# Will this change to a Trainium2 kernel pass its check?

The kernel runs 3 model parts in a row (ditl, mixerb, mamba370) on the 8 cores of one Trainium2 chip. It is written with Tile and Bass and kept as a source tree under src/, which a build step joins into one file. The check builds it, runs it in the instruction-level simulator with the race detector on, and compares the outputs with a reference. The source before the change passes.

## The change

~~~diff
--- a/src/common/memory_map.py
+++ b/src/common/memory_map.py
@@ -124,14 +124,17 @@
 _put("rst2", [128, 32], F32, "msum", "msum")
 _put("tmp2", [128, 8, 32], F32, "msum", "msum")
 _put("y2", [128, 8, 32], BF16, "msum", "end")
-_put("y2_rows", [128, 2, 1024], BF16, "end", "end", at=BUFFERS["w_o"][0])
+for _n in ("00", "01", "10", "11"):
+    _put("y2_rows" + _n, [128, 512], BF16, "end", "end", at=BUFFERS["w_o"][0] if _n == "00" else None)
 _put("mod_all_a", [128, 8, 16], F32, "boot", "end", at=166_400)
 _put("mod_all_b", [128, 8, 32], F32, "boot", "end")
 for _h in "ba":
     _put("mix_all_" + _h, [128, 8, 32], BF16, "boot", "end")
     _put("h2_all_" + _h, [128, 8, 8, 32], BF16, "boot", "end")
     _put("part_all_" + _h, [128, 8, 8, 32], BF16, "boot", "end")
-    _put("y0_all_" + _h, [128, 8, 8, 32], BF16, "boot", "end")
+_put("y0_all_a", [128, 8, 8, 32], BF16, "boot", "end")
+_put("y0_all_b", [128, 8, 6, 32], BF16, "boot", "end")
+_put("y0_rest_b", [128, 8, 2, 32], BF16, "boot", "end")
 _put("stat_all", [1, 2, 8, 32], F32, "boot", "end")
 _put("rms_all", [1, 1, 8, 32], F32, "boot", "end")
 _put("partm_all", [128, 8, 6, 32], BF16, "boot", "end")
--- a/src/common/mlp.py
+++ b/src/common/mlp.py
@@ -18,26 +18,26 @@
         last = max(m for m in range(len(made)) if banks[m] // 2 == pair)
         sec.free(made[last], prog.banks.pair(pair))
     return made
-def down_parts(prog, sec, w, hid, part, made, banks, whole=None, free=()):
+def down_parts(prog, sec, w, hid, part, made, groups, whole=None, free=()):
     nc, pe, act, dve = prog.nc, prog.pe, prog.act, prog.dve
-    tiles, last = part.shape[2], hid.shape[1] - 1
+    last = hid.shape[1] - 1
     for m in range(last + 1):
         pe.after(made[m] if made else None)
-        for i in range(tiles // 2):
+        for i, (bank, tiles) in enumerate(groups):
             if m == 0 and i < len(free):
                 pe.after(free[i])
-            out = prog.banks.f32(banks[i])
-            for ft in (2 * i, 2 * i + 1):
-                inst = nc.tensor.matmul(out[:, ft % 2 * N : (ft % 2 + 1) * N], w[:, m, ft * 128 : (ft + 1) * 128], hid[:, m, :],
-                                        start=m == 0 and ft % 2 == 0, stop=m == last, skip_group_check=True)
+            out = prog.banks.f32(bank)
+            for k, ft in enumerate(tiles):
+                inst = nc.tensor.matmul(out[:, k * N : (k + 1) * N], w[:, m, ft * 128 : (ft + 1) * 128], hid[:, m, :],
+                                        start=m == 0 and k == 0, stop=m == last, skip_group_check=True)
             if m < last:
                 continue
             ready = pe.up(inst)
-            src = out[:, 0 : 2 * N].rearrange("p (f r t) -> p f r t", f=2, r=8)
-            dst = part[:, :, 2 * i : 2 * i + 2, :].rearrange("p r f t -> p f r t")
+            src = out[:, 0 : len(tiles) * N].rearrange("p (f r t) -> p f r t", f=len(tiles), r=8)
+            dst = part[:, :, tiles[0] : tiles[-1] + 1, :].rearrange("p r f t -> p f r t")
             lane = (dve, act)[i % 2]
             lane.after(ready)
             lane.up(nc.vector.tensor_copy(dst, src) if lane is dve else nc.scalar.copy(dst, src))
-            sec.hold(lane, prog.banks.pair(banks[i] // 2), whole or part)
+            sec.hold(lane, prog.banks.pair(bank // 2), whole or part)
     sec.hold(pe, w, hid)
 
--- a/src/common/names.py
+++ b/src/common/names.py
@@ -3,7 +3,7 @@
     "mix_b": "mix_all_b", "mix_a": "mix_all_a",
     "h2_b": "h2_all_b", "h2_a": "h2_all_a",
     "part_b": "part_all_b", "part_a": "part_all_a",
-    "y0_b": "y0_all_b", "y0_a": "y0_all_a",
+    "y0_b": "y0_all_b", "y0_rest": "y0_rest_b", "y0_a": "y0_all_a",
     "stat0": "stat_all", "partm0": "partm_all", "x2": "x2_all",
     "stat1": "stat_all", "partm1": "partm_all", "y1": "y1_all",
     "rms": "rms_all", "partu": "partu_all", "y2": "h2_all_a",
--- a/src/common/store.py
+++ b/src/common/store.py
@@ -1,21 +1,29 @@
-def turn_tile(prog, bank, every, j, tiles):
-    for ft in range(tiles):
+def turn_tile(prog, bank, parts, j):
+    for i, (every, ft) in enumerate((p, ft) for p in parts for ft in range(p.shape[2])):
         for q in range(4):
-            inst = prog.nc.tensor.transpose(bank[32 * q : 32 * q + 32, ft * 128 : (ft + 1) * 128], every[:, 4 * j + q, ft, :], prog.sb("ident")[:])
+            inst = prog.nc.tensor.transpose(bank[32 * q : 32 * q + 32, i * 128 : (i + 1) * 128], every[:, 4 * j + q, ft, :], prog.sb("ident")[:])
     return inst
-def turn_rows(prog, sec, every, tiles, rows, banks, lanes):
+def turn_rows(prog, sec, parts, rows, banks, lanes):
     nc, pe = prog.nc, prog.pe
-    copied = []
+    width = rows.shape[2]
     for j in range(2):
         bank = prog.banks.b16(banks[j])
-        m = pe.up(turn_tile(prog, bank, every, j, tiles))
-        lane, src = lanes[j], bank[:, 0 : tiles * 128]
+        m = pe.up(turn_tile(prog, bank, parts, j))
+        lane, src = lanes[j], bank[:, 0:width]
         lane.after(m)
         m = lane.up(nc.vector.tensor_copy(rows[:, j, :], src) if lane is prog.dve else nc.scalar.copy(rows[:, j, :], src))
         sec.free(m, rows, prog.banks.pair(banks[j] // 2))
-        copied.append(m)
-    sec.hold(pe, every, prog.sb("ident"))
-    return copied
+    sec.hold(pe, prog.sb("ident"), *parts)
+def turn_columns(prog, sec, every, j, half, rows, bank, lane):
+    nc, pe, out = prog.nc, prog.pe, prog.banks.b16(bank)
+    for ft in range(4):
+        for q in range(4):
+            inst = nc.tensor.transpose(out[32 * q : 32 * q + 32, ft * 128 : (ft + 1) * 128], every[:, 4 * j + q, 4 * half + ft, :], prog.sb("ident")[:])
+    m = pe.up(inst)
+    sec.free(m, every, prog.sb("ident"))
+    lane.after(m)
+    m = lane.up(nc.vector.tensor_copy(rows[:], out[:, 0:512]) if lane is prog.dve else nc.scalar.copy(rows[:], out[:, 0:512]))
+    sec.free(m, rows, prog.banks.pair(bank // 2))
 def rows_out(prog, out, first, rows):
     dst = out[first : first + 256, :].rearrange("(j p) f -> p j f", p=128)
     prog.nc.sync.dma_start(out=dst, in_=rows[:])
--- a/src/ditl/attention.py
+++ b/src/ditl/attention.py
@@ -1,4 +1,3 @@
-from src.common import warm
 from src.common.softmax import exponentials, row_max
 from src.ditl import mix, mod, own, qkv
 UNITS = [(qt, head) for qt in (2, 3, 0, 1) for head in (0, 1)]
@@ -11,7 +10,7 @@
     st, ident = sb("stat2"), sb("ident")
     exp, turned, copied, valued = {}, {}, {}, {}
     with prog.section("attention") as sec:
-        sec.hold(pe, sb("qT"), sb("kT"), sb("val"), ident, sb("zeros"))
+        sec.hold(pe, sb("qT"), sb("kT"), sb("val"), ident)
         sec.hold(dve, st)
         mixed = mix.Mixer(prog, sec, UNITS)
         for u in range(DEPTH):
@@ -46,7 +45,6 @@
     rows = slice(64 * head, 64 * head + 64)
     scores, neg_max = prog.banks.f32(S_BANKS[u % 3]), st[:, NEG_MAX + u : NEG_MAX + u + 1]
     pe.after(exp.get(u - 3))
-    warm.fill(prog, scores, 1 if u < DEPTH else 2)
     m = pe.up(nc.tensor.matmul(scores, sb("qT")[rows, qt * 128 : (qt + 1) * 128], sb("kT")[rows, :], start=True, stop=True))
     m = row_max(prog, scores, neg_max, m)
     act.after(turned.get(u - 4))
--- a/src/ditl/ffn.py
+++ b/src/ditl/ffn.py
@@ -4,13 +4,13 @@
 from src.common.elementwise import along
 from src.ditl.config import B_UP, FT, OWN
 ALU = mybir.AluOpType
-UP_BANKS, DOWN_BANKS = (0, 1, 2, 3), (4, 5, 6, 7)
+UP_BANKS, DOWN = (0, 1, 2, 3), ((4, (0, 1)), (5, (2, 3)), (6, (4, 5)), (7, (6, 7)))
 def up(prog, half):
     sb, h2, hid = prog.sb, prog.sb("h2_all_" + half), prog.sb("hid_" + half)
     with prog.section("ffn_up_" + half) as sec:
         tables.load(prog, "gelu")
         if half == "b":
-            warm.keep(prog, sec, DOWN_BANKS[0], 10)
+            warm.keep(prog, sec, DOWN[0][0], 10)
         up_gelu(prog, sec, sb("w_up"), [h2[:, :, ft, :] for ft in range(FT)], hid, sb("col_a")[:, B_UP : B_UP + 4], UP_BANKS)
         if half == "a":
             tables.load(prog, "exp")
@@ -20,7 +20,7 @@
     nc, sb, pool = prog.nc, prog.sb, prog.pool
     hid, x1 = sb("hid_" + half), sb("x1_" + half)
     with prog.section("ffn_down_" + half) as sec:
-        down_parts(prog, sec, sb("w_dn"), hid, sb("part_" + half), None, DOWN_BANKS)
+        down_parts(prog, sec, sb("w_dn"), hid, sb("part_" + half), None, DOWN)
         m = pool.up(nc.gpsimd.tensor_tensor(x1[:], x1[:], along(sb("gated")[:, 1, :], OWN), ALU.add))
         sec.free(m, x1, sb("gated"))
 
--- a/src/ditl/output.py
+++ b/src/ditl/output.py
@@ -1,9 +1,9 @@
 from src.common.store import rows_out, turn_rows
-from src.ditl.config import FT
 BANKS = (6, 7)
 def store(prog, half):
     rows = prog.sb("y0_rows_" + half)
     with prog.section("y0_rows_" + half) as sec:
-        turn_rows(prog, sec, prog.sb("y0_all_" + half), FT, rows, BANKS, (prog.act, prog.dve))
+        parts = [prog.sb(n) for n in (("y0_all_b", "y0_rest_b") if half == "b" else ("y0_all_a",))]
+        turn_rows(prog, sec, parts, rows, BANKS, (prog.act, prog.dve))
     rows_out(prog, prog.outs[0], 256 if half == "b" else 0, rows)
 
--- a/src/mamba370/config.py
+++ b/src/mamba370/config.py
@@ -13,7 +13,7 @@
 U_BANKS = (3, 4, 5, 6)
 GATE_BANK = 7
 CONV_BANKS = (0, 1, 4, 5)
-RUN_BANK, DECAY_BANKS, LINK_BANK, TURN_BANK, MIX_BANKS = 1, (2, 3), 6, 4, (0, 1)
-OUT_BANKS, SS_BANK, SUM_BANK = (2, 3, 5, 7), 6, 2
+RUN_BANK, DECAY_BANKS, LINK_BANK, TURN_BANK, MIX_BANKS = 6, (2, 3), 6, 4, (0, 1)
+OUT, SS_BANK, SUM_BANK = ((2, (0, 1)), (3, (2, 3)), (5, (4, 5)), (7, (6, 7))), 6, 2
 WARM_BANK = 4
 
--- a/src/mamba370/decay.py
+++ b/src/mamba370/decay.py
@@ -1,34 +1,31 @@
 from concourse import mybir
 from src.mamba370.config import A_LOG, DECAY_BANKS, DT_BANK, DT_BIAS, HEADS, RUN_BANK
 ALU, ACTF = mybir.AluOpType, mybir.ActivationFunctionType
-def dt(prog, sec, ready):
+def exponent(prog, sec, *ready):
     nc, sb, act, dve = prog.nc, prog.sb, prog.act, prog.dve
-    pre, low, dts, a, parts, rate = (sb(n) for n in ("dt_pre", "dt_low", "dt", "a", "a_parts", "rate"))
-    src, heads = prog.banks.f32(DT_BANK), sb("heads")
-    rated = act.up(nc.scalar.activation(rate[:], heads[:, A_LOG : A_LOG + HEADS], ACTF.Exp))
+    pre, low, src, heads = sb("dt_pre"), sb("dt_low"), prog.banks.f32(DT_BANK), sb("heads")
+    act.up(nc.scalar.activation(sb("rate")[:], heads[:, A_LOG : A_LOG + HEADS], ACTF.Exp))
     dve.after(*ready)
     for j in range(2):
         m = dve.up(nc.vector.scalar_tensor_tensor(pre[:, j, :], src[:, j * HEADS : (j + 1) * HEADS], sb("tok")[:, j : j + 1],
                                                   heads[:, DT_BIAS : DT_BIAS + HEADS], ALU.mult, ALU.add))
-    read = m
     dve.after(m)
-    m = dve.up(nc.vector.tensor_scalar(low[:], pre[:], -1.0, None, ALU.mult))
-    dve.after(m)
+    dve.after(dve.up(nc.vector.tensor_scalar(low[:], pre[:], -1.0, None, ALU.mult)))
     m = dve.up(nc.vector.tensor_tensor(low[:], low[:], pre[:], ALU.min))
     act.after(m)
     act.after(act.up(nc.scalar.activation(low[:], low[:], ACTF.Exp)))
-    m = act.up(nc.scalar.activation(low[:], low[:], ACTF.Ln, bias=1.0))
-    dve.after(m)
-    m_dt = dve.up(nc.vector.scalar_tensor_tensor(dts[:], pre[:], 0.0, low[:], ALU.max, ALU.add))
-    dve.after(m_dt, rated)
-    m = dve.up(nc.vector.scalar_tensor_tensor(a[:], dts[:], -1.0, rate[:].unsqueeze(1).to_broadcast([128, 2, HEADS]), ALU.mult, ALU.mult))
-    dve.after(m)
-    m = dve.up(nc.vector.tensor_copy(parts[:, 0], a[:]))
-    dve.after(m)
-    m = dve.up(nc.vector.tensor_tensor(parts[:, 1], a[:], parts[:, 0], ALU.subtract))
     sec.hold(act, heads)
     sec.hold(dve, heads)
-    return m_dt, m, read
+    return act.up(nc.scalar.activation(low[:], low[:], ACTF.Ln, bias=1.0))
+def dt(prog, softplus):
+    nc, sb, dve = prog.nc, prog.sb, prog.dve
+    dts, a, parts = sb("dt"), sb("a"), sb("a_parts")
+    dve.after(softplus)
+    m_dt = dve.up(nc.vector.scalar_tensor_tensor(dts[:], sb("dt_pre")[:], 0.0, sb("dt_low")[:], ALU.max, ALU.add))
+    dve.after(m_dt)
+    dve.after(dve.up(nc.vector.scalar_tensor_tensor(a[:], dts[:], -1.0, sb("rate")[:].unsqueeze(1).to_broadcast([128, 2, HEADS]), ALU.mult, ALU.mult)))
+    dve.after(dve.up(nc.vector.tensor_copy(parts[:, 0], a[:])))
+    return m_dt, dve.up(nc.vector.tensor_tensor(parts[:, 1], a[:], parts[:, 0], ALU.subtract))
 def runs(prog, sec, ready, bank_free):
     nc, sb, pe, dve = prog.nc, prog.sb, prog.pe, prog.dve
     parts, step, out = sb("a_parts"), sb("steps"), prog.banks.f32(RUN_BANK)
--- a/src/mamba370/layer.py
+++ b/src/mamba370/layer.py
@@ -8,20 +8,24 @@
         warm.keep(prog, sec, GATE_BANK, 20)
         m_rst, m_tok = norm.roots(prog, sec)
         m_dt = proj.dt(prog, sec)
-        u = {tile: proj.u_tile(prog, tile) for tile in (GET, PUT, VAL, VAL + 1)}
+        u = {GET: proj.u_tile(prog, GET), PUT: proj.u_tile(prog, PUT)}
+        softplus = decay.exponent(prog, sec, m_dt, m_tok)
+        tables.load(prog, "silu")
+        ub = {GET: proj.scale_u(prog, GET, u[GET], m_rst), PUT: proj.scale_u(prog, PUT, u[PUT])}
+        silu = {}
+        for tile, other in ((GET, VAL), (PUT, VAL + 1)):
+            u[other] = proj.u_tile(prog, other)
+            silu[tile] = conv.silu(prog, tile, conv.convolve(prog, tile, (ub[tile], m_rst)))
         gates = proj.gates(prog)
-        m_dt, m_parts, dt_read = decay.dt(prog, sec, (m_dt, m_tok))
-        tables.load(prog, "silu")
-        ub = {GET: proj.scale_u(prog, GET, u[GET], m_rst)}
-        m_neg = decay.runs(prog, sec, m_parts, m_tok)
-        ub |= {tile: proj.scale_u(prog, tile, u[tile]) for tile in (PUT, VAL, VAL + 1)}
+        m_dt, m_parts = decay.dt(prog, softplus)
+        ub |= {tile: proj.scale_u(prog, tile, u[tile]) for tile in (VAL, VAL + 1)}
+        for tile in (VAL, VAL + 1):
+            silu[tile] = conv.silu(prog, tile, conv.convolve(prog, tile, (ub[tile],)))
+        m_neg = decay.runs(prog, sec, m_parts, ub[VAL + 1])
         gu = proj.scale_gates(prog, gates)
-        free = {GET: m_rst, PUT: m_neg, VAL: ub[PUT], VAL + 1: ub[VAL]}
-        silu = {}
-        for tile in (GET, PUT, VAL, VAL + 1):
-            silu[tile] = conv.silu(prog, tile, conv.convolve(prog, tile, (ub[tile], free[tile])))
+        dt_read = softplus
         spread = [decay.spread(prog, sec, 0, dt_read), decay.spread(prog, sec, 1, ub[GET])]
-        linked = mixing.link(prog, sec, silu[GET], silu[PUT], ub[VAL + 1])
+        linked = mixing.link(prog, sec, silu[GET], silu[PUT], m_neg)
         m_vdt = mixing.values(prog, sec, m_dt, silu[VAL], silu[VAL + 1])
         mixing.skips(prog)
         m_sg = conv.silu_gates(prog, gu)
--- a/src/mamba370/out.py
+++ b/src/mamba370/out.py
@@ -4,13 +4,13 @@
 from src.common.mlp import down_parts
 from src.common.norms import inverse_root
 from src.common.partials import add_up
-from src.mamba370.config import EPS, FT, OUT_BANKS, OWN, SS_BANK, SUM_BANK, T, WARM_BANK
+from src.mamba370.config import EPS, FT, OUT, OWN, SS_BANK, SUM_BANK, T, WARM_BANK
 ALU = mybir.AluOpType
 CHANNELS = 2048
 def parts(prog, sec, gated, squares):
     nc, sb, pe, act = prog.nc, prog.sb, prog.pe, prog.act
     part, ss = sb("partu"), prog.banks.f32(SS_BANK)[:, 0:T]
-    down_parts(prog, sec, sb("w_om"), sb("m2g"), part[:, :, 0:FT, :], gated, OUT_BANKS, part)
+    down_parts(prog, sec, sb("w_om"), sb("m2g"), part[:, :, 0:FT, :], gated, OUT, part)
     pe.after(squares[-1])
     for i in range(2):
         inst = nc.tensor.matmul(ss, sb("ones")[:], sb("sqm")[:, i, :], start=i == 0, stop=i == 1)
--- a/src/mamba370/output.py
+++ b/src/mamba370/output.py
@@ -1,9 +1,12 @@
-from src.common.store import rows_out, turn_rows
-from src.mamba370.config import FT
-BANKS = (0, 7)
+from src.common.store import turn_columns
+BANKS = ((0, 3), (5, 7))
 def store(prog):
-    rows = prog.sb("y2_rows")
-    with prog.section("y2_rows") as sec:
-        turn_rows(prog, sec, prog.sb("h2_all_a"), FT, rows, BANKS, (prog.act, prog.dve))
-    rows_out(prog, prog.outs[2], 0, rows)
+    every = prog.sb("h2_all_a")
+    for j in range(2):
+        for half in range(2):
+            rows = prog.sb(f"y2_rows{j}{half}")
+            with prog.section(f"y2_rows{j}{half}") as sec:
+                turn_columns(prog, sec, every, j, half, rows, BANKS[j][half], (prog.dve, prog.act)[half])
+            queue = (prog.nc.sync, prog.nc.scalar)[half]
+            queue.dma_start(out=prog.outs[2][j * 128 : (j + 1) * 128, half * 512 : (half + 1) * 512], in_=rows[:])
 
--- a/src/mixerb/channel_mix.py
+++ b/src/mixerb/channel_mix.py
@@ -1,12 +1,12 @@
 from src.common import tables
 from src.common.mlp import down_parts, up_gelu
-from src.mixerb.config import B_UP, DOWN_BANKS, FT, UP_BANKS
+from src.mixerb.config import B_UP, DOWN, FT, UP_BANKS
 def run(prog, sec, block, ready, copied):
     sb = prog.sb
     hc, hid = sb("hc"), sb("hidm")
     bias = sb("col_b")[:, B_UP[block] : B_UP[block] + 3]
     made = up_gelu(prog, sec, sb(f"cu{block}"), [hc[:, ft, :] for ft in range(FT)], hid, bias, UP_BANKS, ready, (None, None, copied[0]))
-    down_parts(prog, sec, sb(f"cd{block}"), hid, sb(f"partm{block}"), made, DOWN_BANKS, free=(copied[0], copied[1]))
+    down_parts(prog, sec, sb(f"cd{block}"), hid, sb(f"partm{block}"), made, DOWN, free=(copied[0], copied[1], None, made[0]))
     tables.load(prog, "exp")
     sec.hold(prog.pe, hc)
     sec.hold(prog.act, sb("col_b"), hid)
--- a/src/mixerb/config.py
+++ b/src/mixerb/config.py
@@ -11,5 +11,6 @@
 ENTER_BANKS = (0, 3)
 WARM_ROWS = 0
 WARM_BANK = 4
-UP_BANKS, DOWN_BANKS, SUM_BANK = (4, 5, 6), (7, 0, 1), 2
+UP_BANKS, SUM_BANK = (4, 5, 6), 2
+DOWN = ((7, (0, 1)), (0, (2, 3)), (1, (4,)), (4, (5,)))
 
--- a/src/mixerb/output.py
+++ b/src/mixerb/output.py
@@ -1,8 +1,8 @@
 from src.common.store import rows_out, turn_rows
-from src.mixerb.config import FT, ROW_BANKS
+from src.mixerb.config import ROW_BANKS
 def store(prog):
     rows = prog.sb("y1_rows")
     with prog.section("y1_rows") as sec:
-        turn_rows(prog, sec, prog.sb("y1_all"), FT, rows, ROW_BANKS, (prog.act, prog.dve))
+        turn_rows(prog, sec, [prog.sb("y1_all")], rows, ROW_BANKS, (prog.act, prog.dve))
     rows_out(prog, prog.outs[1], 0, rows)
 
--- a/src/mixerb/rows.py
+++ b/src/mixerb/rows.py
@@ -9,11 +9,11 @@
     nc, sb, pe, act, dve = prog.nc, prog.sb, prog.pe, prog.act, prog.dve
     st, h, xn, gain = sb("row_stats"), sb("ht"), sb("xn"), sb(f"g_t{block}")
     tables.load(prog, "gelu")
-    warm.keep(prog, sec, WARM_ROWS, 16 if block else 6)
+    if block:
+        warm.keep(prog, sec, WARM_ROWS, 16)
     counted = columns(prog, sec)
     x = [prog.banks.b16(b)[:, 0:D] for b in ROW_BANKS]
-    turned = [pe.up(turn_tile(prog, prog.banks.b16(ROW_BANKS[j]), every, j, FT)) for j in range(2)]
-    warm.keep(prog, sec, WARM_ROWS, 5)
+    turned = [pe.up(turn_tile(prog, prog.banks.b16(ROW_BANKS[j]), [every], j)) for j in range(2)]
     dve.after(counted)
     shifted = dve.up(nc.vector.scalar_tensor_tensor(st[:, SHIFT : SHIFT + 2], st[:, MEAN : MEAN + 2], -1.0, st[:, RSTD : RSTD + 2], ALU.mult, ALU.mult))
     dve.after(turned[0])
--- a/src/mixerb/token_mix.py
+++ b/src/mixerb/token_mix.py
@@ -13,17 +13,16 @@
         for n in range(2):
             b = B_T[block] + n * HALF
             nc.tensor.matmul(banks.wide(m, HALF)[:, n, :], w1[:, block, m * 128 : (m + 1) * 128], line[0:1, b : b + HALF], start=True, stop=False)
-    for j in range(2):
-        pe.after(ready[j])
-        for m in range(3):
+    for m in range(3):
+        for j in range(2):
+            pe.after(ready[j] if m == 0 else None)
             for n in range(2):
                 inst = nc.tensor.matmul(banks.wide(m, HALF)[:, n, :], tu[:, j, m * 128 : (m + 1) * 128], h[:, j, n * HALF : (n + 1) * HALF],
                                         start=False, stop=j == 1)
-            if j:
-                act.after(pe.up(inst))
-                b = B_TU[block] + m
-                made.append(act.up(nc.scalar.activation(u[:, m, :].rearrange("p (n f) -> p n f", n=2), banks.wide(m, HALF), ACTF.Gelu_apprx_tanh,
-                                                        bias=sb("col_b")[:, b : b + 1])))
+        act.after(pe.up(inst))
+        b = B_TU[block] + m
+        made.append(act.up(nc.scalar.activation(u[:, m, :].rearrange("p (n f) -> p n f", n=2), banks.wide(m, HALF), ACTF.Gelu_apprx_tanh,
+                                                bias=sb("col_b")[:, b : b + 1])))
     tables.load(prog, "exp")
     sec.hold(act, sb("col_b"), u)
     parts = [(j, n, banks.wide(X1_PAIRS[j], HALF)[:, n, :]) for j in range(2) for n in range(2)]
--- a/src/schedule.py
+++ b/src/schedule.py
@@ -56,23 +56,24 @@
     for half in "ba":
         proj.project(prog, half)
         exchange.gather("h2_" + half, sb("h2_" + half))
-    prog.stream.run("loads_block0", mixerb_loads.block(prog, 0), after=sb("h2_all_a"))
+    consts.columns(prog, "b", 7)
     ffn.up(prog, "b")
     ffn.down(prog, "b")
     exchange.scatter("part_b", sb("part_b"))
+    prog.stream.run("loads_block0", mixerb_loads.block(prog, 0), after=sb("part_all_b"))
     ffn.up(prog, "a")
     finish.finish(prog, "b")
-    exchange.gather("y0_b", sb("y0_b"))
+    exchange.gather("y0_b", sb("y0_b")[:, 0:6, :])
     enter.stats(prog, 0, sb("y0_b"))
     exchange.gather_rows("stat0", sb("stat_row"))
+    token_mix.sums_of_up(prog, 0)
     ffn.down(prog, "a")
     exchange.let_pass("y0_all_b")
+    exchange.gather("y0_rest", sb("y0_b")[:, 6:8, :])
     exchange.scatter("part_a", sb("part_a"))
 def mixer(prog):
     sb, exchange = prog.sb, prog.exchange
     load_later(prog)
-    consts.columns(prog, "b", 7)
-    token_mix.sums_of_up(prog, 0)
     block.run(prog, 0, sb("y0_all_b"))
     exchange.scatter("partm0", sb("partm0"))
     finish.finish(prog, "a")
~~~

## Review

The diff moves RUN_BANK from 1 to 6 while LINK_BANK stays 6, and reorders decay.runs in src/mamba370/layer.py. What does the rest of decay.py do with RUN_BANK: who writes it, who reads it, and what releases it?

~~~text
$ cat -n src/mamba370/decay.py | sed -n '1,75p'
1	from concourse import mybir
2	from src.mamba370.config import A_LOG, DECAY_BANKS, DT_BANK, DT_BIAS, HEADS, RUN_BANK
3	ALU, ACTF = mybir.AluOpType, mybir.ActivationFunctionType
4	def dt(prog, sec, ready):
5	    nc, sb, act, dve = prog.nc, prog.sb, prog.act, prog.dve
6	    pre, low, dts, a, parts, rate = (sb(n) for n in ("dt_pre", "dt_low", "dt", "a", "a_parts", "rate"))
7	    src, heads = prog.banks.f32(DT_BANK), sb("heads")
8	    rated = act.up(nc.scalar.activation(rate[:], heads[:, A_LOG : A_LOG + HEADS], ACTF.Exp))
9	    dve.after(*ready)
10	    for j in range(2):
11	        m = dve.up(nc.vector.scalar_tensor_tensor(pre[:, j, :], src[:, j * HEADS : (j + 1) * HEADS], sb("tok")[:, j : j + 1],
12	                                                  heads[:, DT_BIAS : DT_BIAS + HEADS], ALU.mult, ALU.add))
13	    read = m
14	    dve.after(m)
15	    m = dve.up(nc.vector.tensor_scalar(low[:], pre[:], -1.0, None, ALU.mult))
16	    dve.after(m)
17	    m = dve.up(nc.vector.tensor_tensor(low[:], low[:], pre[:], ALU.min))
18	    act.after(m)
19	    act.after(act.up(nc.scalar.activation(low[:], low[:], ACTF.Exp)))
20	    m = act.up(nc.scalar.activation(low[:], low[:], ACTF.Ln, bias=1.0))
21	    dve.after(m)
22	    m_dt = dve.up(nc.vector.scalar_tensor_tensor(dts[:], pre[:], 0.0, low[:], ALU.max, ALU.add))
23	    dve.after(m_dt, rated)
24	    m = dve.up(nc.vector.scalar_tensor_tensor(a[:], dts[:], -1.0, rate[:].unsqueeze(1).to_broadcast([128, 2, HEADS]), ALU.mult, ALU.mult))
25	    dve.after(m)
26	    m = dve.up(nc.vector.tensor_copy(parts[:, 0], a[:]))
27	    dve.after(m)
28	    m = dve.up(nc.vector.tensor_tensor(parts[:, 1], a[:], parts[:, 0], ALU.subtract))
29	    sec.hold(act, heads)
30	    sec.hold(dve, heads)
31	    return m_dt, m, read
32	def runs(prog, sec, ready, bank_free):
33	    nc, sb, pe, dve = prog.nc, prog.sb, prog.pe, prog.dve
34	    parts, step, out = sb("a_parts"), sb("steps"), prog.banks.f32(RUN_BANK)
35	    tri, ones = step[:, 0:128], step[:, 128:256]
36	    pe.after(ready, bank_free)
37	    for j, terms in enumerate((((tri, 0),), ((ones, 0), (tri, 1)))):
38	        n = 0
39	        for mat, tile in terms:
40	            for p in range(2):
41	                inst = nc.tensor.matmul(out[:, j * HEADS : (j + 1) * HEADS], mat, parts[:, p, tile, :], start=n == 0, stop=n == 2 * len(terms) - 1)
42	                n += 1
43	    m = pe.up(inst)
44	    sec.hold(pe, parts, step)
45	    dve.after(m)
46	    return dve.up(nc.vector.tensor_scalar(sb("neg_run")[:].rearrange("p j h -> p (j h)"), out[:, 0 : 2 * HEADS], -1.0, None, ALU.mult))
47	def spread(prog, sec, head, bank_free):
48	    nc, sb, pe = prog.nc, prog.sb, prog.pe
49	    parts, step, out = sb("a_parts"), sb("steps"), prog.banks.f32(DECAY_BANKS[head % 2])
50	    tri2 = step[:, 0:128].unsqueeze(1).to_broadcast([128, 2, 128])
51	    pe.after(bank_free)
52	    nc.tensor.matmul(out[:, 0:384], sb("ident")[:], sb("mask3")[:], start=True, stop=False)
53	    for p in range(2):
54	        nc.tensor.matmul(out[:, 0:384], parts[:, p, 0, head : head + 1].to_broadcast([128, 128]), step[:], start=False, stop=False)
55	        inst = nc.tensor.matmul(out[:, 128:384].rearrange("p (b t) -> p b t", b=2), parts[:, p, 1, head : head + 1].to_broadcast([128, 128]), tri2,
56	                                start=False, stop=p == 1)
57	    sec.hold(pe, sb("mask3"), sb("ident"))
58	    return pe.up(inst)
59	def fade(prog, head, *ready):
60	    nc, sb, act = prog.nc, prog.sb, prog.act
61	    src, out, neg = prog.banks.f32(DECAY_BANKS[head % 2]), sb("fade"), sb("neg_run")
62	    act.after(*ready)
63	    for j, cols in enumerate((slice(0, 256), slice(256, 384))):
64	        m = act.up(nc.scalar.activation(out[:, head, cols], src[:, cols], ACTF.Exp, bias=neg[:, j, head : head + 1]))
65	    return m
~~~

In src/mamba370/decay.py runs waits on its two marks before writing RUN_BANK, and lines 45-46 wait for the matmul and read the bank on DVE. Diff line linked = mixing.link(..., m_neg) now shares bank 6. Which waits do link and its neighbours make, and on which banks?

~~~text
$ cat -n src/mamba370/mixing.py | sed -n '1,75p'
1	from concourse import mybir
2	from src.common.elementwise import along
3	from src.mamba370.config import GET, HEADS, LINK_BANK, MIX_BANKS, PUT, T, TURN_BANK, VAL
4	ALU, ACTF = mybir.AluOpType, mybir.ActivationFunctionType
5	def link(prog, sec, *ready):
6	    nc, sb, pe, dve = prog.nc, prog.sb, prog.pe, prog.dve
7	    uc, out = sb("uc"), prog.banks.f32(LINK_BANK)
8	    pe.after(*ready)
9	    nc.tensor.matmul(out[:, 0:T], uc[:, PUT, 0:128], uc[:, GET, :], start=True, stop=True)
10	    m = pe.up(nc.tensor.matmul(out[:, T : T + 128], uc[:, PUT, 128:256], uc[:, GET, 128:256], start=True, stop=True))
11	    dve.after(m)
12	    return dve.up(nc.vector.tensor_copy(sb("link")[:], out[:, 0:384]))
13	def values(prog, sec, m_dt, *ready):
14	    nc, sb, pe, dve = prog.nc, prog.sb, prog.pe, prog.dve
15	    uc, bank = sb("uc"), prog.banks.b16(TURN_BANK)
16	    pe.after(*ready)
17	    for j in range(2):
18	        for i in range(2):
19	            inst = nc.tensor.transpose(bank[:, j * 256 + i * 128 : j * 256 + (i + 1) * 128], uc[:, VAL + i, j * 128 : (j + 1) * 128], sb("ident")[:])
20	    m = pe.up(inst)
21	    dve.after(m, m_dt)
22	    for j in range(2):
23	        src = bank[:, j * 256 : (j + 1) * 256].rearrange("p (h e) -> p h e", h=HEADS)
24	        dst = sb("vdt")[:, j, :].rearrange("p (h e) -> p h e", h=HEADS)
25	        m = dve.up(nc.vector.tensor_tensor(dst, src, along(sb("dt")[:, j, :], 64), ALU.mult))
26	    return m
27	def weights(prog, head, *ready):
28	    nc, sb, dve = prog.nc, prog.sb, prog.dve
29	    dve.after(*ready)
30	    return dve.up(nc.vector.tensor_tensor(sb("lf")[:, head, :], sb("fade")[:, head, :], sb("link")[:], ALU.mult))
31	def skips(prog):
32	    nc, sb = prog.nc, prog.sb
33	    for i in range(2):
34	        nc.tensor.matmul(prog.banks.f32(MIX_BANKS[i])[:, 0:T], sb("diag")[:, 16 + i, :], sb("uc")[:, VAL + i, :], start=True, stop=True)
35	def heads(prog, i, *ready):
36	    nc, sb, pe = prog.nc, prog.sb, prog.pe
37	    out, vdt, lf = prog.banks.f32(MIX_BANKS[i]), sb("vdt"), sb("lf")
38	    pe.after(*ready)
39	    for h in (2 * i, 2 * i + 1):
40	        rows = slice(64 * (h % 2), 64 * (h % 2) + 64)
41	        nc.tensor.matmul(out[rows, 0:T], vdt[:, 0, h * 64 : (h + 1) * 64], lf[:, h, 0:T], start=False, stop=False, skip_group_check=True)
42	        inst = nc.tensor.matmul(out[rows, 128:T], vdt[:, 1, h * 64 : (h + 1) * 64], lf[:, h, T:384], start=False, stop=True, skip_group_check=True)
43	    return pe.up(inst)
44	def gate(prog, i, g_o, *ready):
45	    nc, sb, act, dve = prog.nc, prog.sb, prog.act, prog.dve
46	    m2 = sb("m2")
47	    dve.after(*ready)
48	    m = dve.up(nc.vector.tensor_tensor(m2[:, i, :], prog.banks.f32(MIX_BANKS[i])[:, 0:T], sb("sg")[:, i, :], ALU.mult))
49	    act.after(m)
50	    squared = act.up(nc.scalar.activation(sb("sqm")[:, i, :], m2[:, i, :], ACTF.Square))
51	    dve.after(m)
52	    return dve.up(nc.vector.tensor_scalar(sb("m2g")[:, i, :], m2[:, i, :], g_o, None, ALU.mult)), squared
~~~

The diff's layer.py hunk reorders projection, scaling and convolution. What is the full order of the old layer and what follows the hunk?

~~~text
$ cat -n src/mamba370/layer.py | sed -n '1,60p'
1	from src.common import tables, warm
2	from src.mamba370 import conv, decay, mixing, norm, out, proj
3	from src.mamba370.config import GATE_BANK, GET, G_O, HEADS, PUT, VAL
4	def run(prog):
5	    sb = prog.sb
6	    act, dve = prog.act, prog.dve
7	    with prog.section("mamba") as sec:
8	        warm.keep(prog, sec, GATE_BANK, 20)
9	        m_rst, m_tok = norm.roots(prog, sec)
10	        m_dt = proj.dt(prog, sec)
11	        u = {tile: proj.u_tile(prog, tile) for tile in (GET, PUT, VAL, VAL + 1)}
12	        gates = proj.gates(prog)
13	        m_dt, m_parts, dt_read = decay.dt(prog, sec, (m_dt, m_tok))
14	        tables.load(prog, "silu")
15	        ub = {GET: proj.scale_u(prog, GET, u[GET], m_rst)}
16	        m_neg = decay.runs(prog, sec, m_parts, m_tok)
17	        ub |= {tile: proj.scale_u(prog, tile, u[tile]) for tile in (PUT, VAL, VAL + 1)}
18	        gu = proj.scale_gates(prog, gates)
19	        free = {GET: m_rst, PUT: m_neg, VAL: ub[PUT], VAL + 1: ub[VAL]}
20	        silu = {}
21	        for tile in (GET, PUT, VAL, VAL + 1):
22	            silu[tile] = conv.silu(prog, tile, conv.convolve(prog, tile, (ub[tile], free[tile])))
23	        spread = [decay.spread(prog, sec, 0, dt_read), decay.spread(prog, sec, 1, ub[GET])]
24	        linked = mixing.link(prog, sec, silu[GET], silu[PUT], ub[VAL + 1])
25	        m_vdt = mixing.values(prog, sec, m_dt, silu[VAL], silu[VAL + 1])
26	        mixing.skips(prog)
27	        m_sg = conv.silu_gates(prog, gu)
28	        tables.load(prog, "exp")
29	        fades = [decay.fade(prog, h, spread[h], m_neg) for h in (0, 1)]
30	        for h in (2, 3):
31	            spread.append(decay.spread(prog, sec, h, fades[h - 2]))
32	            fades.append(decay.fade(prog, h, spread[h]))
33	        lf = [mixing.weights(prog, h, fades[h], linked) for h in range(HEADS)]
34	        prog.pe.after(gu)
35	        warm.keep(prog, sec, GATE_BANK, 4)
36	        gated, squares = [], []
37	        for i in range(2):
38	            m = mixing.heads(prog, i, lf[2 * i + 1], m_vdt)
39	            g, s = mixing.gate(prog, i, sb("col_b")[:, G_O + i : G_O + i + 1], m, m_sg)
40	            gated.append(g)
41	            squares.append(s)
42	        out.parts(prog, sec, gated, squares)
43	        tables.load(prog, "exp")
44	        work = [sb(n) for n in ("rst", "tok", "ub", "gu", "uc", "sg", "dt_pre", "dt_low", "dt", "a", "a_parts", "rate", "neg_run",
45	                                "fade", "link", "lf", "vdt", "m2", "m2g", "sqm", "diag", "col_b", "ident")]
46	        for lane in prog.lanes:
47	            sec.hold(lane, *work)
48	        for lane in (act, dve):
49	            sec.hold(lane, *prog.banks.pairs)
~~~

The same hunk calls proj.u_tile, proj.scale_u, proj.gates and proj.scale_gates in a new order. Which banks do these functions write and read, on which engines, and behind which waits?

~~~text
$ cat -n src/mamba370/proj.py | sed -n '1,80p'
1	from concourse import mybir
2	from src.common.elementwise import across
3	from src.mamba370.config import DT_BANK, GATE_BANK, HEADS, KT, T, U_BANKS, W_DT, W_GATE, W_U
4	ALU = mybir.AluOpType
5	def dt(prog, sec):
6	    nc, sb, pe = prog.nc, prog.sb, prog.pe
7	    y, w, out = sb("y1_all"), sb("w_in"), prog.banks.f32(DT_BANK)
8	    for j in range(2):
9	        for q in range(4):
10	            for ft in range(KT):
11	                inst = nc.tensor.matmul(out[32 * q : 32 * q + 32, j * HEADS : (j + 1) * HEADS], y[:, 4 * j + q, ft, :], w[:, ft, W_DT : W_DT + HEADS],
12	                                        start=ft == 0, stop=ft == KT - 1)
13	    sec.hold(pe, y, w)
14	    return pe.up(inst)
15	def channels(prog, out, first):
16	    nc, pe, y, w = prog.nc, prog.pe, prog.sb("y1_all"), prog.sb("w_in")
17	    for ft in range(KT):
18	        inst = nc.tensor.matmul(out, w[:, ft, first : first + 128], y[:, :, ft, :], start=ft == 0, stop=ft == KT - 1)
19	    return pe.up(inst)
20	def u_tile(prog, tile):
21	    return channels(prog, prog.banks.f32(U_BANKS[tile])[:, 0:T], W_U[tile])
22	def gates(prog):
23	    out = prog.banks.f32(GATE_BANK)
24	    for i in range(2):
25	        m = channels(prog, out[:, i * T : (i + 1) * T], W_GATE + 128 * i)
26	    return m
27	def scale_u(prog, tile, *ready):
28	    nc, sb, dve = prog.nc, prog.sb, prog.dve
29	    dve.after(*ready)
30	    return dve.up(nc.vector.tensor_tensor(sb("ub")[:, tile, 3 : 3 + T], prog.banks.f32(U_BANKS[tile])[:, 0:T], sb("rst")[:], ALU.mult))
31	def scale_gates(prog, *ready):
32	    nc, sb, dve = prog.nc, prog.sb, prog.dve
33	    dve.after(*ready)
34	    src = prog.banks.f32(GATE_BANK)[:, 0 : 2 * T].rearrange("p (i t) -> p i t", i=2)
35	    return dve.up(nc.vector.tensor_tensor(sb("gu")[:], src, across(sb("rst")[:], 2), ALU.mult))
~~~

The hunk passes conv.convolve a tuple (ub, m_rst) or (ub,) instead of (ub, free). What does convolve wait on, and which bank of CONV_BANKS (0, 1, 4, 5) does each tile overwrite?

~~~text
$ cat -n src/mamba370/conv.py | sed -n '1,60p'
1	from concourse import mybir
2	from src.mamba370.config import CONV_BANKS, T
3	ACTF = mybir.ActivationFunctionType
4	def convolve(prog, tile, ready):
5	    nc, sb, pe = prog.nc, prog.sb, prog.pe
6	    out = prog.banks.f32(CONV_BANKS[tile])[:, 0:T]
7	    pe.after(*ready)
8	    for tap in range(4):
9	        inst = nc.tensor.matmul(out, sb("diag")[:, 4 * tile + tap, :], sb("ub")[:, tile, tap : tap + T], start=tap == 0, stop=tap == 3)
10	    return pe.up(inst)
11	def silu(prog, tile, ready):
12	    nc, sb, act = prog.nc, prog.sb, prog.act
13	    act.after(ready)
14	    return act.up(nc.scalar.activation(sb("uc")[:, tile, :], prog.banks.f32(CONV_BANKS[tile])[:, 0:T], ACTF.Silu))
15	def silu_gates(prog, ready):
16	    nc, sb, act = prog.nc, prog.sb, prog.act
17	    act.after(ready)
18	    return act.up(nc.scalar.activation(sb("sg")[:].rearrange("p i t -> p (i t)"), sb("gu")[:].rearrange("p i t -> p (i t)"), ACTF.Silu))
~~~

conv.py line 7 waits on the tuple given; banks 4, 5 and 6 change hands through DVE marks ub and m_neg, so link after m_neg looks ordered. Bank 1, now behind m_rst, is open. Beyond Mamba, schedule.py moves columns, loads, token_mix.sums_of_up and splits the y0_b gather. What order surrounds them?

~~~text
$ cat -n src/schedule.py | sed -n '1,80p'
1	from src.common import consts
2	from src.common.program import Program
3	from src.common.loading import vector_rows
4	from src.ditl import loads as ditl_loads
5	from src.ditl import attention, ffn, finish, mod, norm1, output, own, proj, qkv
6	from src.mamba370 import layer as mamba_layer
7	from src.mamba370 import loads as mamba_loads
8	from src.mamba370 import norm as mamba_norm
9	from src.mamba370 import out as mamba_out
10	from src.mamba370 import output as mamba_output
11	from src.mamba370 import setup as mamba_setup
12	from src.mixerb import block, enter, sums, token_mix
13	from src.mixerb import loads as mixerb_loads
14	from src.mixerb import output as mixerb_output
15	def run(tc, ins, outs):
16	    prog = Program(tc, ins, outs)
17	    with tc.manual_schedule(), prog.exchange.open() as handle:
18	        prog.exchange.attach(handle)
19	        prog.stream.run("loads_vectors", ditl_loads.vectors(prog), "act")
20	        prog.stream.run("loads_first", ditl_loads.first(prog))
21	        consts.first(prog)
22	        mod.first(prog)
23	        prog.exchange.gather("mod_a", prog.sb("mod_mine_a"))
24	        load_own(prog)
25	        load_ditl(prog)
26	        ditl(prog)
27	        mixer(prog)
28	        mamba(prog)
29	def load_ditl(prog):
30	    vec = prog.sb("vec_b")
31	    vectors = vector_rows(vec, mixerb_loads.vectors(prog.ins)) + mamba_loads.vectors(prog, vec)
32	    prog.stream.run("loads_ditl", ditl_loads.rest(prog) + mixerb_loads.rows(prog) + [(vec, vectors)])
33	def load_own(prog):
34	    vec = prog.sb("vec_b")
35	    prog.read_rank("pool")
36	    loads = ditl_loads.sliced(prog, consts.dram(prog.nc)) + [(vec, mamba_loads.own_taps(prog, vec))]
37	    prog.stream.run("loads_own", loads, "pool")
38	def load_later(prog):
39	    prog.read_rank("sp")
40	    loads = mixerb_loads.block(prog, 1) + mamba_loads.all_of(prog) + mamba_loads.own_values(prog)
41	    prog.stream.run("loads_later", loads, after=prog.sb("y0_all_b"))
42	def ditl(prog):
43	    sb, exchange = prog.sb, prog.exchange
44	    consts.columns(prog, "m", 7)
45	    consts.columns(prog, "a", 7)
46	    mod.add_ones(prog)
47	    norm1.normalize(prog)
48	    qkv.project(prog)
49	    attention.attend(prog)
50	    exchange.gather("mod_b", sb("mod_mine_b"))
51	    for half in "ba":
52	        exchange.scatter("mix_" + half, sb("mixT_" + half))
53	    mod.add_rest(prog)
54	    own.biases(prog)
55	    consts.later(prog)
56	    for half in "ba":
57	        proj.project(prog, half)
58	        exchange.gather("h2_" + half, sb("h2_" + half))
59	    prog.stream.run("loads_block0", mixerb_loads.block(prog, 0), after=sb("h2_all_a"))
60	    ffn.up(prog, "b")
61	    ffn.down(prog, "b")
62	    exchange.scatter("part_b", sb("part_b"))
63	    ffn.up(prog, "a")
64	    finish.finish(prog, "b")
65	    exchange.gather("y0_b", sb("y0_b"))
66	    enter.stats(prog, 0, sb("y0_b"))
67	    exchange.gather_rows("stat0", sb("stat_row"))
68	    ffn.down(prog, "a")
69	    exchange.let_pass("y0_all_b")
70	    exchange.scatter("part_a", sb("part_a"))
71	def mixer(prog):
72	    sb, exchange = prog.sb, prog.exchange
73	    load_later(prog)
74	    consts.columns(prog, "b", 7)
75	    token_mix.sums_of_up(prog, 0)
76	    block.run(prog, 0, sb("y0_all_b"))
77	    exchange.scatter("partm0", sb("partm0"))
78	    finish.finish(prog, "a")
79	    output.store(prog, "b")
80	    token_mix.sums_of_up(prog, 1)
~~~

The diff's memory_map.py hunk adds y0_rest_b and shortens y0_all_b. Where do the row tiles lie and in which phases do they live?

~~~text
$ cat -n src/common/memory_map.py | sed -n '72,151p'
72	_put("val", [128, 4, 128], BF16, "qkv", "attn")
73	for _i in range(4):
74	    _put(f"prob{_i}", [128, 512], BF16, "attn", "attn")
75	for _i in range(4):
76	    _put(f"probT{_i}", [128, 4, 128], BF16, "attn", "attn")
77	for _i in range(2):
78	    _put(f"mix{_i}", [128, 128], BF16, "attn", "attn")
79	_put("xo", [64, 1024], BF16, "boot", "norm1")
80	_put("xoT", [128, 8, 64], F32, "norm1", "proj")
81	for _h in "ba":
82	    _put("mixT_" + _h, [128, 8, 32], BF16, "attn", "proj")
83	    _put("x1_" + _h, [128, 8, 32], F32, "proj", "sum0")
84	    _put("x1h_" + _h, [128, 8, 32], BF16, "proj", "proj")
85	    _put("h2_" + _h, [128, 8, 32], BF16, "proj", "ffn")
86	    _put("y0_" + _h, [128, 8, 32], BF16, "fin", "sum0")
87	_put("diag", [128, 18, 128], BF16, "boot", "mixing")
88	_put("ub", [128, 4, 260], BF16, "boot", "min")
89	for _h in "ba":
90	    _put("hid_" + _h, [128, 4, 256], BF16, "ffn", "ffn", at=_x - 8192 if _h == "b" else None)
91	    _put("part_" + _h, [128, 8, 8, 32], BF16, "ffn", "fin")
92	_put("y0_rows_b", [128, 2, 1024], BF16, "fin", "tok1", at=BUFFERS["hT"][0])
93	_put("y0_rows_a", [128, 2, 1024], BF16, "fin", "sum1")
94	_put("ht", [128, 2, 768], BF16, "tok0", "tok1", at=BUFFERS["w_mod_a"][0])
95	_put("u", [128, 3, 768], BF16, "tok0", "tok1")
96	_put("x1m", [128, 2, 768], BF16, "tok0", "sum1")
97	_put("xc", [128, 2, 768], BF16, "chan0", "chan1")
98	_put("hidm", [128, 3, 256], BF16, "chan0", "chan1")
99	_put("hc", [128, 6, 256], BF16, "chan0", "chan1", at=BUFFERS["prob0"][0])
100	_put("xn", [128, 768], BF16, "tok0", "tok1")
101	for _i in range(2):
102	    _put(f"partm{_i}", [128, 8, 6, 32], BF16, f"chan{_i}", f"sum{_i}")
103	_put("x2_own", [128, 6, 32], BF16, "sum0", "sum0")
104	_put("y1", [128, 6, 32], BF16, "sum1", "end")
105	_put("y1_rows", [128, 2, 768], BF16, "min", "end", at=BUFFERS["prob0"][0])
106	_put("row_stats", [128, 6], F32, "tok0", "tok1", at=BUFFERS["stat2"][0])
107	_put("stat3", [128, 2, 20], F32, "tok0", "chan1", at=BUFFERS["stat1"][0])
108	_put("uc", [128, 4, 256], BF16, "min", "mixing", at=BUFFERS["w_o"][0])
109	_put("rst", [128, 256], F32, "min", "min")
110	_put("tok", [128, 2], F32, "min", "min")
111	_put("gu", [128, 2, 256], F32, "min", "min")
112	_put("sg", [128, 2, 256], BF16, "min", "mixing")
113	for _n in ("dt_pre", "dt_low", "dt", "a", "neg_run"):
114	    _put(_n, [128, 2, 4], F32, "min", "mixing")
115	_put("a_parts", [128, 2, 2, 4], BF16, "min", "mixing")
116	_put("rate", [128, 4], F32, "min", "mixing")
117	_put("fade", [128, 4, 384], BF16, "min", "mixing")
118	_put("link", [128, 384], BF16, "min", "mixing")
119	_put("lf", [128, 4, 384], BF16, "mixing", "mixing")
120	_put("vdt", [128, 2, 256], BF16, "mixing", "mixing")
121	for _n in ("m2", "m2g", "sqm"):
122	    _put(_n, [128, 2, 256], BF16, "mixing", "mout")
123	_put("partu", [128, 8, 9, 32], BF16, "mout", "msum")
124	_put("rst2", [128, 32], F32, "msum", "msum")
125	_put("tmp2", [128, 8, 32], F32, "msum", "msum")
126	_put("y2", [128, 8, 32], BF16, "msum", "end")
127	_put("y2_rows", [128, 2, 1024], BF16, "end", "end", at=BUFFERS["w_o"][0])
128	_put("mod_all_a", [128, 8, 16], F32, "boot", "end", at=166_400)
129	_put("mod_all_b", [128, 8, 32], F32, "boot", "end")
130	for _h in "ba":
131	    _put("mix_all_" + _h, [128, 8, 32], BF16, "boot", "end")
132	    _put("h2_all_" + _h, [128, 8, 8, 32], BF16, "boot", "end")
133	    _put("part_all_" + _h, [128, 8, 8, 32], BF16, "boot", "end")
134	    _put("y0_all_" + _h, [128, 8, 8, 32], BF16, "boot", "end")
135	_put("stat_all", [1, 2, 8, 32], F32, "boot", "end")
136	_put("rms_all", [1, 1, 8, 32], F32, "boot", "end")
137	_put("partm_all", [128, 8, 6, 32], BF16, "boot", "end")
138	_put("x2_all", [128, 8, 6, 32], BF16, "boot", "end")
139	_put("y1_all", [128, 8, 6, 32], BF16, "boot", "end")
140	_put("partu_all", [128, 8, 9, 32], BF16, "boot", "end")
~~~

Diff calls exchange.gather, gather_rows, let_pass and scatter, and consts.columns and sums_of_up. Where is sums_of_up defined, and which lines name y0_all_b, zeros and the bank constants?

~~~text
$ grep -rnE 'def (gather|gather_rows|let_pass|scatter|columns|sums_of_up|section|stats|roots|keep|fill)\b|y0_|DT_BANK|SQ_BANK|_BANKS? ?=|_BANKS?, .*=|"zeros"|^GET|PUT, ' src
src/ditl/norm1.py:6:WARM_BANK = 4
src/ditl/norm1.py:11:    def stats(j):
src/ditl/mix.py:3:O_BANKS, T_BANK = (4, 5), 6
src/ditl/output.py:5:    rows = prog.sb("y0_rows_" + half)
src/ditl/output.py:6:    with prog.section("y0_rows_" + half) as sec:
src/ditl/output.py:7:        turn_rows(prog, sec, prog.sb("y0_all_" + half), FT, rows, BANKS, (prog.act, prog.dve))
src/ditl/mod.py:4:BANK, COND_BANK = 6, 4
src/ditl/finish.py:10:    parts, x1, y0, mod = sb("part_all_" + half), sb("x1_" + half), sb("y0_" + half), view(prog)
src/ditl/attention.py:5:S_BANKS, PT_BANKS = (0, 1, 2), (3, 7)
src/ditl/attention.py:14:        sec.hold(pe, sb("qT"), sb("kT"), sb("val"), ident, sb("zeros"))
src/ditl/ffn.py:7:UP_BANKS, DOWN_BANKS = (0, 1, 2, 3), (4, 5, 6, 7)
src/ditl/qkv.py:6:Q_BANK, K_BANK, V_BANK = 4, 7, 6
src/ditl/qkv.py:7:WARM_BANK = 5
src/mixerb/sums.py:16:        warm.keep(prog, sec, WARM_BANK, 14 if block == 0 else 18)
src/mixerb/config.py:9:ROW_BANKS, STAT_BANK, X1_PAIRS, TURN_BANKS = (6, 7), 5, (3, 0), (2, 3)
src/mixerb/config.py:10:W1_BANK = 5
src/mixerb/config.py:11:ENTER_BANKS = (0, 3)
src/mixerb/config.py:13:WARM_BANK = 4
src/mixerb/config.py:14:UP_BANKS, DOWN_BANKS, SUM_BANK = (4, 5, 6), (7, 0, 1), 2
src/mixerb/rows.py:31:def columns(prog, sec):
src/mixerb/enter.py:3:def stats(prog, block, x):
src/mixerb/channel_mix.py:9:    down_parts(prog, sec, sb(f"cd{block}"), hid, sb(f"partm{block}"), made, DOWN_BANKS, free=(copied[0], copied[1]))
src/mixerb/token_mix.py:46:def sums_of_up(prog, block):
src/schedule.py:41:    prog.stream.run("loads_later", loads, after=prog.sb("y0_all_b"))
src/schedule.py:65:    exchange.gather("y0_b", sb("y0_b"))
src/schedule.py:66:    enter.stats(prog, 0, sb("y0_b"))
src/schedule.py:69:    exchange.let_pass("y0_all_b")
src/schedule.py:76:    block.run(prog, 0, sb("y0_all_b"))
src/schedule.py:86:    exchange.gather("y0_a", sb("y0_a"))
src/common/warm.py:1:def fill(prog, out, n):
src/common/warm.py:3:        inst = prog.nc.tensor.matmul(out, prog.sb("ident")[:], prog.sb("zeros")[:], start=True, stop=True)
src/common/warm.py:5:def keep(prog, sec, bank, n):
src/common/warm.py:7:    sec.free(prog.pe.up(inst), prog.sb("zeros"), prog.sb("ident"), prog.banks.pair(bank // 2))
src/common/names.py:6:    "y0_b": "y0_all_b", "y0_a": "y0_all_a",
src/common/memory_map.py:16:_put("zeros", [128, 512], BF16, "boot", "end")
src/common/memory_map.py:86:    _put("y0_" + _h, [128, 8, 32], BF16, "fin", "sum0")
src/common/memory_map.py:92:_put("y0_rows_b", [128, 2, 1024], BF16, "fin", "tok1", at=BUFFERS["hT"][0])
src/common/memory_map.py:93:_put("y0_rows_a", [128, 2, 1024], BF16, "fin", "sum1")
src/common/memory_map.py:134:    _put("y0_all_" + _h, [128, 8, 8, 32], BF16, "boot", "end")
src/common/consts.py:16:        m = pool.up(nc.gpsimd.memset(sb("zeros")[:], 0.0))
(69 lines in all)
~~~

schedule.py lines 65 and 69 gather y0_b and pass y0_all_b; the map lines 92-127 show fixed placements. The hazards now are the count of the split gather, the queue order, the sums_of_up banks held early, and the y2 rows. Where do the exchange functions, section helpers and columns lie?

~~~text
$ grep -rnE 'def .*self|col_b"|^def columns|^class |y0_rest|let_pass' src/common
src/common/arena.py:16:class Arena:
src/common/arena.py:17:    def __init__(self, nc):
src/common/arena.py:26:    def __getitem__(self, name):
src/common/banks.py:4:class Banks:
src/common/banks.py:5:    def __init__(self, nc):
src/common/banks.py:7:    def pair(self, i):
src/common/banks.py:9:    def f32(self, bank):
src/common/banks.py:11:    def b16(self, bank):
src/common/banks.py:13:    def wide(self, i, cols):
src/common/stream.py:2:class Queue:
src/common/stream.py:3:    def __init__(self, tc, name, engine):
src/common/stream.py:8:class Stream:
src/common/stream.py:9:    def __init__(self, prog):
src/common/stream.py:13:    def run(self, name, loads, queue="sp", after=None):
src/common/lanes.py:3:class Lane:
src/common/lanes.py:4:    def __init__(self, tc, name, engine):
src/common/lanes.py:7:    def up(self, inst):
src/common/lanes.py:11:    def after(self, *marks):
src/common/lanes.py:15:class Section:
src/common/lanes.py:16:    def __init__(self, prog, name):
src/common/lanes.py:18:    def __enter__(self):
src/common/lanes.py:24:    def free(self, mark, *tensors):
src/common/lanes.py:26:    def hold(self, lane, *tensors):
src/common/lanes.py:28:    def loaded(self, sem, count, *tensors):
src/common/lanes.py:30:    def __exit__(self, kind, value, trace):
src/common/memory_map.py:35:_put("col_b", [128, 74], F32, "boot", "end")
src/common/consts.py:37:def columns(prog, name, bank, table=None):
src/common/exchange.py:2:class Exchange:
src/common/exchange.py:3:    def __init__(self, prog):
src/common/exchange.py:6:    def open(self):
src/common/exchange.py:9:    def attach(self, handle):
src/common/exchange.py:11:    def _send(self, name, mine, **pattern):
src/common/exchange.py:15:    def gather(self, name, mine):
src/common/exchange.py:18:    def scatter(self, name, mine):
src/common/exchange.py:21:    def gather_rows(self, name, mine):
src/common/exchange.py:23:    def let_pass(self, buffer):
src/common/program.py:9:class Program:
src/common/program.py:10:    def __init__(self, tc, ins, outs):
src/common/program.py:18:    def read_rank(self, queue):
src/common/program.py:20:    def section(self, name):
(42 lines in all)
~~~

The grep put Exchange in src/common/exchange.py, col_b at memory_map.py:35 (boot to end), and columns at consts.py:37. The split gather, y0_b then y0_rest around let_pass, is open. How does a gather count arrivals and pick destination shape, and what does let_pass wait for?

~~~text
$ cat -n src/common/exchange.py | sed -n '1,40p'
1	from src.common.names import BUFFER
2	class Exchange:
3	    def __init__(self, prog):
4	        self.prog = prog
5	        self.slot = {name: i for i, name in enumerate(BUFFER)}
6	    def open(self):
7	        outs = [self.prog.sb(name)[:] for name in dict.fromkeys(BUFFER.values())]
8	        return self.prog.tc.collective(replica_groups=[list(range(8))], sems=len(BUFFER), shared_outs=outs)
9	    def attach(self, handle):
10	        self.handle = handle
11	    def _send(self, name, mine, **pattern):
12	        sem, every = self.handle.sems[self.slot[name]], self.prog.sb(BUFFER[name])
13	        inc = self.handle.remote_dma_broadcast_einops(every[:], mine[:], remote_sem=sem, **pattern)
14	        self.handle.wait_inc(sem, inc, acquire=[every[:]])
15	    def gather(self, name, mine):
16	        dims = " ".join("abcd"[: len(mine.shape) - 1])
17	        self._send(name, mine, repeat=f"R p {dims} -> S p R {dims}")
18	    def scatter(self, name, mine):
19	        dims = " ".join("abcd"[: len(mine.shape) - 2])
20	        self._send(name, mine, rearrange=f"R p S {dims} -> S p R {dims}")
21	    def gather_rows(self, name, mine):
22	        self._send(name, mine, repeat="R p w t -> S p w R t")
23	    def let_pass(self, buffer):
24	        nc = self.prog.nc
25	        nc.gpsimd.keepalive_nop([nc.gpsimd.lower_ap(self.prog.sb(buffer)[:])])
~~~

schedule.py line 75 is moved ahead of ffn.down a, and the diff swaps the loop order in token_mix.py. Which banks and tiles does sums_of_up take, and which banks does the swapped loop use?

~~~text
$ cat -n src/mixerb/token_mix.py | sed -n '1,65p'
1	from concourse import mybir
2	from src.common import tables
3	from src.mixerb.config import B_T, B_TD, B_TU, HALF, W1_BANK, X1_PAIRS
4	ACTF = mybir.ActivationFunctionType
5	def mix(prog, sec, block, every, ready, free):
6	    nc, sb, banks = prog.nc, prog.sb, prog.banks
7	    pe, act = prog.pe, prog.act
8	    h, u, tu, td, line, ones, w1 = sb("ht"), sb("u"), sb(f"tu{block}"), sb(f"td{block}"), sb("rows"), sb("ones_row"), sb("w1")
9	    sec.hold(pe, h, tu, td, line, ones, u, w1, every, sb("ident"))
10	    made = []
11	    pe.after(free)
12	    for m in range(3):
13	        for n in range(2):
14	            b = B_T[block] + n * HALF
15	            nc.tensor.matmul(banks.wide(m, HALF)[:, n, :], w1[:, block, m * 128 : (m + 1) * 128], line[0:1, b : b + HALF], start=True, stop=False)
16	    for j in range(2):
17	        pe.after(ready[j])
18	        for m in range(3):
19	            for n in range(2):
20	                inst = nc.tensor.matmul(banks.wide(m, HALF)[:, n, :], tu[:, j, m * 128 : (m + 1) * 128], h[:, j, n * HALF : (n + 1) * HALF],
21	                                        start=False, stop=j == 1)
22	            if j:
23	                act.after(pe.up(inst))
24	                b = B_TU[block] + m
25	                made.append(act.up(nc.scalar.activation(u[:, m, :].rearrange("p (n f) -> p n f", n=2), banks.wide(m, HALF), ACTF.Gelu_apprx_tanh,
26	                                                        bias=sb("col_b")[:, b : b + 1])))
27	    tables.load(prog, "exp")
28	    sec.hold(act, sb("col_b"), u)
29	    parts = [(j, n, banks.wide(X1_PAIRS[j], HALF)[:, n, :]) for j in range(2) for n in range(2)]
30	    for j, n, out in parts:
31	        pe.after(made[0] if j else None)
32	        first = B_TD[block] + j * 128
33	        nc.tensor.matmul(out, line[0:1, first : first + 128], ones[0:1, 0:HALF], start=True, stop=False)
34	        for ft in range(3):
35	            for q in range(4):
36	                nc.tensor.matmul(out[32 * q : 32 * q + 32, ft * 128 : (ft + 1) * 128], every[:, 4 * j + q, 3 * n + ft, :], sb("ident")[:],
37	                                 start=False, stop=False)
38	    mixed = []
39	    for m in range(3):
40	        pe.after(made[m])
41	        for j, n, out in parts:
42	            inst = nc.tensor.matmul(out, td[:, m, j * 128 : (j + 1) * 128], u[:, m, n * HALF : (n + 1) * HALF], start=False, stop=m == 2)
43	            if m == 2 and n == 1:
44	                mixed.append(pe.up(inst))
45	    return mixed
46	def sums_of_up(prog, block):
47	    nc, sb, pe, act, w1 = prog.nc, prog.sb, prog.pe, prog.act, prog.sb("w1")
48	    tu, out = sb(f"tu{block}"), prog.banks.f32(W1_BANK)[0:1, 0:384]
49	    with prog.section(f"w_tu_sums{block}") as sec:
50	        for j in range(2):
51	            inst = nc.tensor.matmul(out, sb("ones")[:, 0:1], tu[:, j, :], start=j == 0, stop=j == 1)
52	        m = pe.up(inst)
53	        sec.free(m, tu, sb("ones"))
54	        act.after(m)
55	        m = act.up(nc.scalar.copy(w1[:, block, :], out))
56	        sec.free(m, w1, prog.banks.pair(W1_BANK // 2))
~~~

A send signals the semaphore of its own slot, which wait_inc ties to the receiving buffer, and the swapped token loop keeps both ready waits. sums_of_up, now ahead of ffn.down a on PE, needs tu0. Do tu0 and the other block-0 weights overlie bytes that live until ffn, such as w_dn, hid_a or part_a?

~~~text
$ cat -n src/common/memory_map.py | sed -n '1,72p'
1	from concourse import mybir
2	from src.common.phases import PHASE
3	F32, BF16 = mybir.dt.float32, mybir.dt.bfloat16
4	SLAB = 212_000
5	BUFFERS = {}
6	_at = {"next": 0}
7	def _put(name, shape, dtype, born, dies, at=None):
8	    size = 4 if dtype == F32 else 2
9	    for d in shape[1:]:
10	        size *= d
11	    off = _at["next"] if at is None else at
12	    BUFFERS[name] = (off, shape, dtype, PHASE[born], PHASE[dies])
13	    _at["next"] = off + size + -size % 32
14	    return _at["next"]
15	_put("ident", [128, 128], BF16, "boot", "end", at=0)
16	_put("zeros", [128, 512], BF16, "boot", "end")
17	_put("steps", [128, 384], BF16, "boot", "end")
18	_put("mask3", [128, 384], BF16, "boot", "end")
19	_put("ones", [128, 128], BF16, "boot", "end")
20	_put("pick32", [128, 2, 32], F32, "boot", "boot")
21	_put("pick", [128, 2, 32], BF16, "boot", "end")
22	_put("b_v", [1, 128], BF16, "boot", "qkv")
23	_put("rows", [1, 2176], BF16, "boot", "sum1")
24	_put("w1", [1, 2, 384], BF16, "attn", "sum1")
25	_put("one", [1, 1], F32, "boot", "end")
26	_put("one_row", [1, 128], F32, "boot", "end")
27	_put("stat_row", [1, 2, 32], F32, "fin", "sum0")
28	_put("rms_row", [1, 1, 32], F32, "sum1", "sum1")
29	_put("ones_row", [1, 512], BF16, "boot", "end")
30	_put("vec_a", [22, 128], BF16, "boot", "attn")
31	_put("vec_m", [48, 128], BF16, "boot", "mod")
32	_put("vec_b", [74, 128], BF16, "boot", "attn")
33	_put("col_a", [128, 22], F32, "boot", "end")
34	_put("col_m", [128, 48], F32, "boot", "qkv")
35	_put("col_b", [128, 74], F32, "boot", "end")
36	_put("eps", [128, 2], F32, "boot", "end")
37	_put("heads", [128, 12], BF16, "boot", "end")
38	_put("skip", [128, 4], F32, "boot", "end")
39	_put("cond_in", [1, 128], BF16, "boot", "mod")
40	_put("cond", [128, 1], BF16, "mod", "mod")
41	_put("mod_mine_a", [128, 16], F32, "mod", "mod")
42	_put("mod_mine_b", [128, 32], F32, "mod", "mod")
43	_put("mod", [128, 48], F32, "norm1", "end")
44	_put("stat1", [128, 4, 16], F32, "norm1", "norm1")
45	_put("gated", [128, 2, 8], F32, "norm1", "end")
46	_put("cen", [128, 8, 32], F32, "proj", "end")
47	_put("sq", [128, 8, 32], BF16, "proj", "end")
48	_put("root", [128, 32], F32, "proj", "end")
49	_put("stat2", [128, 64], F32, "attn", "attn")
50	_put("w_mod_a", [128, 2048], BF16, "boot", "mod", at=16_384)
51	_put("w_mod_b", [128, 4096], BF16, "boot", "mod")
52	_put("w_q", [128, 8, 128], BF16, "boot", "qkv")
53	_put("w_k", [128, 8, 128], BF16, "boot", "qkv")
54	_put("w_v", [128, 8, 128], BF16, "boot", "qkv")
55	_put("w_o", [128, 8, 1024], BF16, "boot", "proj")
56	_put("w_up", [128, 8, 512], BF16, "boot", "ffn")
57	_put("w_dn", [128, 4, 1024], BF16, "boot", "ffn")
58	for _i in range(2):
59	    _put(f"g_t{_i}", [128, 768], BF16, "boot", "sum1")
60	    _put(f"tu{_i}", [128, 2, 384], BF16, "boot", "sum1")
61	    _put(f"td{_i}", [128, 3, 256], BF16, "boot", "sum1")
62	    _put(f"cu{_i}", [128, 6, 384], BF16, "boot", "sum1")
63	    _put(f"cd{_i}", [128, 3, 768], BF16, "boot", "sum1")
64	_put("w_in", [128, 8, 772], BF16, "boot", "min")
65	_put("w_om", [128, 2, 1024], BF16, "boot", "mout")
66	for _i in range(4):
67	    _x = _put(f"x{_i}", [128, 1024], BF16, "boot", "norm1", at=111_744 if _i == 0 else None)
68	_put("xh", [128, 4, 1024], BF16, "norm1", "norm1")
69	_put("hT", [128, 8, 512], BF16, "norm1", "qkv")
70	_put("qT", [128, 512], BF16, "qkv", "attn")
71	_put("kT", [128, 512], BF16, "qkv", "attn")
72	_put("val", [128, 4, 128], BF16, "qkv", "attn")
~~~

memory_map.py lines 50-68 pack w_dn and the block-0 weights one after another, so tu0 does not overlie w_dn; the offsets of hid_a and part_a were not worked out here. norm.py, lanes.py and enter.py stayed unread.

## Verdict

1. The change reorders Mamba, moves RUN_BANK to 6, moves sums_of_up ahead of ffn.down a, splits the y0_b gather and the y2 store, and gives the last Mixer tile bank 4.
2. Bank 6: runs waits for ub[VAL + 1], the DVE read of the projection (proj.py:30). link then waits for m_neg, the DVE read at decay.py:46. Both handovers are closed.
3. Bank 1: runs formerly waited for m_tok. Now convolve waits for ub[PUT], a DVE mark that follows the DVE wait on m_tok in exponent. Banks 4 and 5 follow ub[VAL] and ub[VAL + 1].
4. rate: ACT writes it before softplus, which DVE awaits. DT_BANK: softplus follows its DVE reads. spread reads a_parts after runs on PE.
5. Order weighs most: PE meets sums_of_up before ffn.down a. tu0 follows part_all_b, whose scatter is issued earlier, and memory_map.py:57-63 keeps tu0 off w_dn. No cycle was found; stream.py is unread.
6. y0_rest has its own slot semaphore (exchange.py:5, 12) and is sent after let_pass. The Mixer reads tiles 3n + ft, at most 5 (token_mix.py:36), within the six kept.
7. Both ready waits precede the first gelu; bank 4 waits for made[0]. Four y2 tiles of 1024 bytes fill the old 4096.
8. Open, with low weight: lanes.py and Section internals, norm.py, enter.py, the limit on semaphores.

Forecast: passes.

## The check

~~~text
tile_stack_ditl_mixerb_mamba370.py: 56 modules, 1771 lines
Relative error of output 0 in the simulator: 2.312e-03
Relative error of output 1 in the simulator: 5.176e-03
Relative error of output 2 in the simulator: 6.714e-03
1 passed
~~~

## What the pass rests on

The check passed with the three outputs near the reference, which does not show why. The handover of bank 6 from the DVE read at the end of runs to link on PE rests on m_neg, if marks are plain engine counts. How do Lane.up and Lane.after turn marks into waits, and do sections add any per-bank wait?

~~~text
$ cat -n src/common/lanes.py | sed -n '1,45p'
1	from concourse import mybir
2	ENGINES = ("pe", "act", "dve", "pool")
3	class Lane:
4	    def __init__(self, tc, name, engine):
5	        self.name, self.eng, self.n = name, engine, 0
6	        self.sem = tc.alloc_semaphore("lane_" + name)
7	    def up(self, inst):
8	        inst.then_inc(self.sem, 1)
9	        self.n += 1
10	        return (self, self.n)
11	    def after(self, *marks):
12	        for m in marks:
13	            if m is not None:
14	                self.eng.wait_ge(m[0].sem, m[1])
15	class Section:
16	    def __init__(self, prog, name):
17	        self.prog, self.name, self.done, self.held = prog, name, {}, []
18	    def __enter__(self):
19	        for lane in self.prog.lanes:
20	            lane.n = 0
21	        self.guard = self.prog.tc.tile_critical(name=self.name, done=self.done)
22	        self.guard.__enter__()
23	        return self
24	    def free(self, mark, *tensors):
25	        self.done.setdefault((mark[0].sem, mark[1]), []).extend(t[:] for t in tensors)
26	    def hold(self, lane, *tensors):
27	        self.held.append((lane, tensors))
28	    def loaded(self, sem, count, *tensors):
29	        self.done.setdefault((sem, count), []).extend(t[:] for t in tensors)
30	    def __exit__(self, kind, value, trace):
31	        if kind is None:
32	            for lane, tensors in [h for h in self.held if h[0].n]:
33	                self.free((lane, lane.n), *tensors)
34	            for lane in self.prog.lanes:
35	                if lane.n:
36	                    self.done.setdefault((lane.sem, lane.n), [])
37	        return self.guard.__exit__(kind, value, trace)
38	def make_lanes(tc):
39	    nc = tc.nc
40	    return [Lane(tc, n, e) for n, e in zip(ENGINES, (nc.tensor, nc.scalar, nc.vector, nc.gpsimd))]
~~~

lanes.py shows marks as counts on one semaphore per engine, reset per section; free lists tensors under the count of the mark it is given, and hold under the lane's last count. So inside the mamba section the explicit waits order bank 6. Does link still follow the DVE read of the bank when its wait names the earlier mark ub[VAL + 1]?

The mark m_neg guards bank 6 inside one section: runs writes the sums there on PE, DVE reads them at the end of runs, and link overwrites columns 0 to 383 of the same bank. With ub[VAL + 1] the count is met before runs starts. The waits for silu[GET] and silu[PUT] concern ACT reads of banks 0 and 1, and spread waits for softplus and ub[GET]. PE may then write bank 6 while DVE reads it, with no order between them.

~~~diff
--- a/src/mamba370/layer.py
+++ b/src/mamba370/layer.py
@@ -25,7 +25,7 @@
         gu = proj.scale_gates(prog, gates)
         dt_read = softplus
         spread = [decay.spread(prog, sec, 0, dt_read), decay.spread(prog, sec, 1, ub[GET])]
-        linked = mixing.link(prog, sec, silu[GET], silu[PUT], m_neg)
+        linked = mixing.link(prog, sec, silu[GET], silu[PUT], ub[VAL + 1])
         m_vdt = mixing.values(prog, sec, m_dt, silu[VAL], silu[VAL + 1])
         mixing.skips(prog)
         m_sg = conv.silu_gates(prog, gu)
~~~

A data race is likely: the build should succeed and the race detector should stop the run with a RaceCondition in PSUM bank 6 between the link matmul on PE and the DVE read of the run sums.

~~~text
tile_stack_ditl_mixerb_mamba370.py: 56 modules, 1771 lines
E   concourse.bass_interp.WorkerRaceCondition: Worker process crashed during simulation: 1 (exit code 1), 2 (exit code 1), 3 (exit code 1), 4 (exit code 1), 5 (exit code 1), 6 (exit code 1), 7 (exit code 1), 8 (exit code 1)
E   Worker 1 raised bass_rust.PsumBankConflict: PSUM bank conflict (core 0): PE WRITE(pair3) and the earlier DVE READ(pair3) both use PSUM bank 6, partitions 0-31, and nothing orders them: the earlier instruction is DVE instruction #158 and engine PE is only synchronized with DVE instructions through #157. Two engines may not access one 2048-byte PSUM bank within the same 32-partition quadrant at the same time, reads included and whether or not their bytes overlap (here partitions 0-127 on DVE and 0-127 on PE): the bank is one single-ported RAM per partition and the hardware does not arbitrate. On trn2 the NEFF runs to completion and NRT reports TRAINIUM_NC_ERROR_TYPE_PSUM_COLLISION (NRT_EXEC_COMPLETED_WITH_ERR, code 1004), a colliding read can return corrupted data and a colliding Activation or DVE write is mostly dropped; measured for every pairing of a PE write, an Activation read or write and a DVE read or write in one block, clean across quadrants and across banks. Order the two with a semaphore wait, or put them on different banks. (neuron-cc's scheduler fences such pairs, in a
E   Prior Instruction I-2623 : DVE TensorScalarPtr wait:S[lane_pe]>=140 out=[dt.float32@timed_kernel/neg_run_211_set:[[8, 128], [1, 8]]] in=[dt.float32@pair3_set:[[1024, 128], [1, 8]], -1] op0=AluOpType.mult reverse0=False op1=AluOpType.bypass reverse1=False apply_transpose=False is_tensor_scalar_addr=False is_scalar_tensor_tensor=False is_tensor_tensor_scan=False negate_second_output=False  update:S[lane_dve]++1 layer=timed_kernel
E   Current Instruction I-2641 :  PE Matmult wait:S[lane_dve]>=157 out=[dt.float32@pair3_set:[[1024, 128], [1, 256]]] in=[dt.bfloat16@timed_kernel/uc_202_set:[[1024, 128], [1, 256]], dt.bfloat16@timed_kernel/uc_202_set+256:[[1024, 128], [1, 128]]] start_tensor_calc=True stop_tensor_calc=True tile_size=(128, 128) tile_position=(0, 0)  layer=timed_kernel
E   Prior READ AP: PhysicalAccessPattern(ap=[[1024, 128], [1, 8]], offset=0, dtype=dt.float32, dynamic_ap_info=None, memref='pair3', memsetref='pair3_set', shape_register=None, bass_ap=None)
E   Current WRITE AP: PhysicalAccessPattern(ap=[[1024, 128], [1, 256]], offset=0, dtype=dt.float32, dynamic_ap_info=None, memref='pair3', memsetref='pair3_set', shape_register=None, bass_ap=None)
E   Prior Instruction Traceback:
E     File "test_sim_stack_ditl_mixerb_mamba370.py", line 1161, in test_tile_stack_ditl_mixerb_mamba370
E       _rtest()
E     File "test_sim_stack_ditl_mixerb_mamba370.py", line 867, in test_tile_stack_ditl_mixerb_mamba370
E       _ret = tile_stack_ditl_mixerb_mamba370_kernel(tc, ins, outs)
E     File "src/main.py:8, in tile_stack_ditl_mixerb_mamba370_kernel
E       schedule__run(tc, ins, outs)
E     File "src/schedule.py:28, in schedule__run
E       schedule__mamba(prog)
E     File "src/schedule.py:98, in schedule__mamba
E       mamba370_layer__run(prog)
E     File "src/mamba370/layer.py:24, in mamba370_layer__run
E       m_neg = mamba370_decay__runs(prog, sec, m_parts, ub[mamba370_config__VAL + 1])
E     File "src/mamba370/decay.py:43, in mamba370_decay__runs
E       return dve.up(nc.vector.tensor_scalar(sb("neg_run")[:].rearrange("p j h -> p (j h)"), out[:, 0 : 2 * mamba370_config__HEADS], -1.0, None, mamba370_decay__ALU.mult))
E   Current Instruction Traceback:
E     File "test_sim_stack_ditl_mixerb_mamba370.py", line 1161, in test_tile_stack_ditl_mixerb_mamba370
E       _rtest()
E     File "test_sim_stack_ditl_mixerb_mamba370.py", line 867, in test_tile_stack_ditl_mixerb_mamba370
E       _ret = tile_stack_ditl_mixerb_mamba370_kernel(tc, ins, outs)
E     File "src/main.py:8, in tile_stack_ditl_mixerb_mamba370_kernel
E       schedule__run(tc, ins, outs)
E     File "src/schedule.py:28, in schedule__run
E       schedule__mamba(prog)
E     File "src/schedule.py:98, in schedule__mamba
E       mamba370_layer__run(prog)
E     File "src/mamba370/layer.py:28, in mamba370_layer__run
E       linked = mamba370_mixing__link(prog, sec, silu[mamba370_config__GET], silu[mamba370_config__PUT], ub[mamba370_config__VAL + 1])
E     File "src/mamba370/mixing.py:9, in mamba370_mixing__link
E       nc.tensor.matmul(out[:, 0:mamba370_config__T], uc[:, mamba370_config__PUT, 0:128], uc[:, mamba370_config__GET, :], start=True, stop=True)
E   (The other workers' errors are in this exception's `raised`, and on stderr.)
1 failed
~~~

## Why

In the changed src/mamba370/layer.py, decay.runs writes its sums to PSUM bank 6 after ub[VAL + 1], and mixing.link overwrites that bank after m_neg, the mark of the DVE read at the end of runs. With ub[VAL + 1] in place of m_neg, PE waited for DVE count 157 while the read was DVE instruction 158, and worker 1 raised PsumBankConflict. The runs do not isolate the other parts of the change, such as the split gather or the earlier sums_of_up.

In both passing versions the next PE write to the bank of the run sums, by convolve for PUT before the change and by link after it, waited for m_neg; with link waiting for the earlier DVE mark instead, the check failed.

Read before the verdict: src/mamba370/decay.py:1-75, src/mamba370/mixing.py:1-75, src/mamba370/layer.py:1-60, src/mamba370/proj.py:1-80, src/mamba370/conv.py:1-60, src/schedule.py:1-80, src/common/memory_map.py:72-151, src/common/exchange.py:1-40, src/mixerb/token_mix.py:1-65, src/common/memory_map.py:1-72.
